# Will this change to a Trainium2 kernel pass its check?

The kernel runs 3 model parts in a row (unet, mamba780, pythia1b) on the 8 cores of one Trainium2 chip. It is written with Tile and Bass and kept as a source tree under src/, which a build step joins into one file. The check builds it, runs it in the instruction-level simulator with the race detector on, and compares the outputs with a reference. The source before the change passes.

## The change

~~~diff
--- a/src/unet/attend.py
+++ b/src/unet/attend.py
@@ -1,32 +1,35 @@
 from concourse import mybir
 from src.common import pe, softmax
 from src.common.tables import EXP, preload
-from src.unet import qkv
+from src.unet.qkv import Heads
 ALU = mybir.AluOpType
 UNITS = ((0, 0), (1, 0), (0, 1), (1, 1), (0, 2), (1, 2), (2, 0), (2, 1), (0, 3), (1, 3))
 SCORE, TURN, OUT, MIX = (0, 1, 2), (3, 4), (5, 6), 7
 N = len(UNITS)
+ON_DVE = (3, 5, 7, 9)
+ORDER = "V0 s0 s1 e0 s2 V1 e1 t0 V2 s3 e2 t1 V3 w0 Q e3 t2 s4 w1 A e4 t3 s5 w2 B e5 t4 w3 C s6 e6 t5 w4 s7 e7 t6 w5 s8 e8 t7 w6 s9 e9 t8 w7 t9 w8 w9"
 def run(k, n):
     nc, a = k.nc, k.arena
     T, A, V, bank, ident = nc.tensor, nc.scalar, nc.vector, a.bank, a["ident"]
-    kT, qT, kq3, q3, v = (a["un." + n] for n in ("kT", "qT", "kq3", "q3", "v"))
     p, pT, mix, total, nmax = (a["un." + n] for n in ("p", "pT", "mix", "sum", "nmax"))
     with k.sections.open("un.attend") as s:
         preload(k, EXP)
-        ready, rest = qkv.run(k, s, n)
-        s.act.hold(T, ready["qT"])
-        s.dve.hold(T, ready["kT"])
+        heads = Heads(k, s, n)
+        kT, qT, kq3, q3, v = heads.kT, heads.qT, heads.kq3, heads.q3, heads.v
         scored, highest, raised, turned, copied, mixed, scaled = ([0] * N for _ in range(7))
         def score(u):
             h, i = UNITS[u]
             if u >= 3:
                 s.act.hold(T, raised[u - 3])
             if h == 2:
-                s.aux.hold(T)
-                s.act.hold(T, ready["third"])
+                s.dve.hold(T, heads.shifted)
+            elif i < 2:
+                s.act.hold(T, heads.asked)
+                s.dve.hold(T, heads.keyed)
+            else:
+                s.dve.hold(T, heads.asked_rest)
             q, key = (q3[:, 128 * i : 128 * i + 128], kq3[0:64, :]) if h == 2 else (qT[64 * h : 64 * h + 64, 128 * i : 128 * i + 128], kT[64 * h : 64 * h + 64, :])
             scored[u] = s.pe.up(T.matmul(bank[SCORE[u % 3]][:, :], lhsT=q, rhs=key, start=True, stop=True))
-        def peak(u):
             s.pe.hold(V, scored[u])
             highest[u] = softmax.peak(nc, s, nmax[:, u : u + 1], bank[SCORE[u % 3]][:, :])
         def soften(u):
@@ -36,28 +39,29 @@
             raised[u] = softmax.power(nc, s, p[:, u % 3, :], bank[SCORE[u % 3]][:, :], nmax[:, u : u + 1], total[:, u : u + 1])
         def turn(u):
             s.act.hold(T, raised[u])
-            if u == 0:
-                s.dve.hold(T, ready["v"])
-                s.act.hold(T, ready["third"])
             if u >= 2:
-                s.act.hold(T, copied[u - 2])
+                line, count = copied[u - 2]
+                line.hold(T, count)
             half = a.half(TURN[u % 2])
             turned[u] = s.pe.up(pe.turn(T, half, (p[:, u % 3, 128 * r : 128 * r + 128] for r in range(4)), ident[:, :]))
-            s.pe.hold(A, turned[u])
+            line, e, copy = (s.dve, V, V.tensor_copy) if u in ON_DVE else (s.act, A, A.copy)
+            s.pe.hold(e, turned[u])
             if u >= 3:
-                s.pe.hold(A, mixed[u - 3])
-            copied[u] = s.act.up(A.copy(out=pT[:, u % 3, :], in_=half[:, 0:512]))
+                s.pe.hold(e, mixed[u - 3])
+            copied[u] = line, line.up(copy(out=pT[:, u % 3, :], in_=half[:, 0:512]))
         def weigh(u):
             h, i = UNITS[u]
-            s.act.hold(T, copied[u])
-            if u >= 2:
-                s.dve.hold(T, scaled[u - 2])
+            line, count = copied[u]
+            line.hold(T, count)
+            s.dve.hold(T, scaled[u - 2] if u >= 2 else heads.valued[3])
             out = bank[OUT[u % 2]][:, 0:64]
             mixed[u] = s.pe.up(pe.group(T, out, ((pT[:, u % 3, 128 * r : 128 * r + 128], v[:, r, 64 * h : 64 * h + 64]) for r in range(4))))
             s.act.hold(V, raised[u])
             softmax.inverse(nc, s, total[:, u : u + 1])
             s.pe.hold(V, mixed[u])
             scaled[u] = s.dve.up(V.tensor_scalar(out=mix[:, i, 64 * h : 64 * h + 64], in0=out, scalar1=total[:, u : u + 1], scalar2=None, op0=ALU.mult))
+            if u in after:
+                send(*after[u])
         def send(out, cols, tiles):
             s.dve.hold(T)
             half, n = a.half(MIX), out.shape[0]
@@ -66,28 +70,15 @@
             s.dve.done(out)
         pair, third = slice(0, 128), slice(128, 192)
         after = {3: (a["un.mixsa"], pair, (0, 1)), 5: (a["un.mixsb"], pair, (2,)), 7: (a["un.mixs3"], third, (0, 1)), 9: (a["un.mixsc"], pair, (3,))}
-        for u in (0, 1):
-            score(u)
-            peak(u)
-        soften(0)
-        ready["v"], ready["third"] = rest()
-        score(2)
-        peak(2)
-        for u in range(N + 1):
-            if u + 3 < N:
-                score(u + 3)
-                peak(u + 3)
-            if u + 1 < N:
-                soften(u + 1)
-            if u < N:
-                turn(u)
-            if u:
-                weigh(u - 1)
-                if u - 1 in after:
-                    send(*after[u - 1])
+        steps = {"s": score, "e": soften, "t": turn, "w": weigh, "V": heads.value}
+        pieces = {"Q": heads.rest, "A": lambda: heads.third(0), "B": lambda: heads.third(1), "C": heads.shift}
+        heads.first()
+        for step in ORDER.split():
+            pieces[step]() if step in pieces else steps[step[0]](int(step[1:]))
+        heads.owned()
         s.pe.owns(kT, qT, kq3, q3, v, ident)
-        s.act.owns(qT, kq3)
-        s.dve.owns(kT, v)
+        s.act.owns(qT)
+        s.dve.owns(kT, qT, kq3, q3, v)
         for c in (s.pe, s.act, s.dve):
             c.owns(p, pT, mix, total, nmax, *bank)
 
--- a/src/unet/norm.py
+++ b/src/unet/norm.py
@@ -81,18 +81,22 @@
         if on_act:
             return s.act, s.act.up(A.activation(out=out, in_=src, func=ACT.Silu if silu else ACT.Identity, bias=bias, scale=scale))
         return s.dve, s.dve.up(V.tensor_scalar(out=out, in0=src, scalar1=scale, scalar2=bias, op0=ALU.mult, op1=ALU.add))
-    for half, whole, parts in ((0, 3, ((3, 6), (6, 10))), (1, 0, ((0, 5), (5, 10)))):
-        for t in range(whole if silu else ROW):
-            done = affine(half, t, silu)
-            ready[half].append((s.act, edge()) if silu and t == 0 else done)
-        for lo, hi in parts if silu else ():
+    for t in range(0 if silu else ROW):
+        for half in (0, 1):
+            ready[half].append(affine(half, t, half and t % 3))
+    for half, whole, parts in ((0, 3, ((3, 6), (6, 10))), (1, 0, ((0, 5), (5, 10)))) if silu else ():
+        for t in range(whole):
+            done = affine(half, t, True)
+            ready[half].append(done if t else (s.act, edge()))
+        for lo, hi in parts:
             s.dve.hold(A, [affine(half, t, False)[1] for t in range(lo, hi)][-1])
             cols = H[:, lo:hi, PAD + 256 * half + half : PAD + 256 * half + 256]
             ready[half].extend([(s.act, s.act.up(A.activation(out=cols, in_=cols, func=ACT.Silu)))] * (hi - lo))
     every = [AB, H, *R[0], *R[1]]
     s.dve.owns(*every)
+    s.act.owns(AB, H, *R[not silu])
     if silu:
-        s.act.owns(AB, H, *R[0], mid)
+        s.act.owns(mid)
         s.dve.owns(mid)
     s.pe.owns(H)
     return ready
--- a/src/unet/plan.py
+++ b/src/unet/plan.py
@@ -5,7 +5,7 @@
         "vec", 0,
         ("un.g1", [80, 2], BF16), ("un.b1", [80, 2], BF16), ("un.g2", [80, 2], BF16), ("un.b2", [80, 2], BF16),
         ("un.g3", [80, 2], BF16), ("un.b3", [80, 2], BF16),
-        ("un.bq", [128, 1], BF16), ("un.bk", [128, 1], BF16), ("un.b3kq", [128, 1], BF16), ("un.colf", [128, 3], F32),
+        ("un.bq", [128, 1], BF16), ("un.bk", [128, 1], BF16), ("un.b3kq", [128, 1], BF16), ("un.colf", [128, 4], F32),
         ("un.cb1", [2, 160], BF16), ("un.cb2", [1, 160], BF16), ("un.bo", [1, 160], BF16), ("un.bv", [1, 192], BF16),
         ("un.st", [80, 4, 6], F32), ("un.mv", [80, 2], F32), ("un.gm", [80, 2], F32), ("un.ga", [80, 2], F32), ("un.var", [80, 1], F32), ("un.mid", [128, 5, 2], F32),
         *((f"un.ab{n}", [80, 4], F32) for n in "01"), *((f"un.AB{n}", [128, 5, 4], F32) for n in "01"),
--- a/src/unet/qkv.py
+++ b/src/unet/qkv.py
@@ -5,46 +5,56 @@
 from src.unet.config import EOF_SCALE, PAD, ROW
 ALU = mybir.AluOpType
 ACT = mybir.ActivationFunctionType
-def run(k, s, n):
-    nc, a = k.nc, k.arena
-    T, bank, A, V = nc.tensor, a.bank, nc.scalar, nc.vector
-    kT, qT, kq3, q3, v, col = a["un.kT"], a["un.qT"], a["un.kq3"], a["un.q3"], a["un.v"], a["un.colf"]
-    KQ3, KT, QT, VAL = bank[7], bank[0], bank[1], bank[2:6]
-    three, H, normed = ((KQ3, a["un.w3"]), (KT, a["un.wk2"]), (QT, a["un.wq2"])), a["un.H"], norm.apply(k, s, n, False)
-    def project(side, at_once):
-        made, order = [], [(n, t) for t in range(ROW) for n in range(3)]
-        for n, t in order if at_once else sorted(order):
-            acc, w = three[n]
-            line, count = normed[side][t]
-            if n == 0:
-                line.hold(T, count)
-            ins = T.matmul(acc[:, 256 * side : 256 * side + 256], lhsT=w[:, t, :], rhs=H[:, t, PAD + 256 * side : PAD + 256 * side + 256], start=t == 0, stop=t == ROW - 1)
-            if t == ROW - 1:
-                made.append(s.pe.up(ins))
-        return made
-    def value(i):
-        at = PAD + 128 * i
-        terms = [(a["ones"][0:1, 0:128], a["un.bv"][:, :])] + [(H[:, t, at : at + 128], a["un.wv2"][:, t, :]) for t in range(ROW)]
-        s.pe.hold(V, s.pe.up(group(T, VAL[i][:, 0:192], terms)))
-        return s.dve.up(V.tensor_copy(out=v[:, i, :], in_=VAL[i][:, 0:192]))
-    project(0, True)
-    value(0)
-    value(1)
-    made = project(1, False)
-    s.pe.hold(A, made[0])
-    s.act.up(A.activation(out=kq3[64:128, :], in_=KQ3[64:128, :], func=ACT.Identity, bias=col[64:128, 2:3], scale=EOF_SCALE))
-    s.pe.hold(V, made[1])
-    keyed = s.dve.up(V.tensor_scalar(out=kT[:, :], in0=KT[:, :], scalar1=col[:, 0:1], scalar2=None, op0=ALU.add))
-    s.pe.hold(A, made[2])
-    asked = s.act.up(A.activation(out=qT[:, :], in_=QT[:, :], func=ACT.Identity, bias=col[:, 1:2], scale=EOF_SCALE))
-    s.act.chain(A)
-    s.aux.up(A.dma_start(out=q3[:, :], in_=kq3[64:128, bass.ds(k.apid % 2 * 256, 256)]), 16)
-    s.pe.owns(a["un.wv2"], a["un.bv"], a["ones"], *(w for _, w in three))
-    s.act.owns(col)
-    s.aux.owns(kq3, q3)
-    s.dve.owns(col)
-    def rest():
-        last = [value(i) for i in (2, 3)][-1]
-        return last, s.act.up(A.activation(out=kq3[0:64, :], in_=KQ3[0:64, :], func=ACT.Identity, bias=col[0:64, 2:3], scale=1.0))
-    return {"qT": asked, "kT": keyed}, rest
+KEYS, FIRST, VALUE, REST = 3, 4, (5, 6), 7
+class Heads:
+    def __init__(self, k, s, n):
+        self.k, self.s, self.T, self.V, self.valued = k, s, k.nc.tensor, k.nc.vector, []
+        self.normed = norm.apply(k, s, n, False)
+        for name in ("kT", "qT", "kq3", "q3", "v", "H", "wk2", "wq2", "wv2", "w3", "colf"):
+            setattr(self, name, k.arena["un." + name])
+    def _times(self, out, w, first, last, tiles=range(ROW)):
+        for t in tiles:
+            ins = self.T.matmul(out, lhsT=w[:, t, :], rhs=self.H[:, t, PAD + first : PAD + last], start=t == 0, stop=t == ROW - 1)
+        return ins
+    def first(self):
+        k, s, A, col, bank = self.k, self.s, self.k.nc.scalar, self.colf, self.k.arena.bank
+        for t in range(ROW):
+            for half in (0, 1):
+                line, count = self.normed[half][t]
+                line.hold(self.T, count)
+            self._times(bank[KEYS][:, :], self.wk2, 0, 512, (t,))
+            ins = self._times(bank[FIRST][:, 0:256], self.wq2, 0, 256, (t,))
+        made = s.pe.up(ins)
+        s.pe.hold(A, made)
+        self.asked = s.act.up(A.activation(out=self.qT[:, 0:256], in_=bank[FIRST][:, 0:256], func=ACT.Identity, bias=col[:, 1:2], scale=EOF_SCALE))
+        s.pe.hold(self.V, made)
+        self.keyed = s.dve.up(self.V.tensor_scalar(out=self.kT[:, :], in0=bank[KEYS][:, :], scalar1=col[:, 0:1], scalar2=None, op0=ALU.add))
+    def value(self, i):
+        s, a, at, out = self.s, self.k.arena, PAD + 128 * i, self.k.arena.bank[VALUE[i % 2]][:, 0:192]
+        if i >= 2:
+            s.dve.hold(self.T, self.valued[i - 2])
+        terms = [(a["ones"][0:1, 0:128], a["un.bv"][:, :])] + [(self.H[:, t, at : at + 128], self.wv2[:, t, :]) for t in range(ROW)]
+        s.pe.hold(self.V, s.pe.up(group(self.T, out, terms)))
+        self.valued.append(s.dve.up(self.V.tensor_copy(out=self.v[:, i, :], in_=out)))
+    def rest(self):
+        s, acc = self.s, self.k.arena.bank[REST][:, 0:256]
+        s.pe.hold(self.V, s.pe.up(self._times(acc, self.wq2, 256, 512)))
+        self.asked_rest = s.dve.up(self.V.tensor_scalar(out=self.qT[:, 256:512], in0=acc, scalar1=EOF_SCALE, scalar2=self.colf[:, 1:2], op0=ALU.mult, op1=ALU.add))
+    def third(self, part):
+        s, acc, col = self.s, self.k.arena.bank[REST][:, :], self.colf
+        s.dve.hold(self.T, self.asked_rest)
+        ins = self._times(acc, self.w3, 0, 512, range(5 * part, 5 * part + 5))
+        if part:
+            s.pe.hold(self.V, s.pe.up(ins))
+            self.thirds = s.dve.up(self.V.tensor_scalar(out=self.kq3[:, :], in0=acc, scalar1=col[:, 3:4], scalar2=col[:, 2:3], op0=ALU.mult, op1=ALU.add))
+    def shift(self):
+        s, acc = self.s, self.k.arena.bank[REST]
+        s.dve.hold(self.T, self.thirds)
+        s.pe.hold(self.V, s.pe.up(self.T.matmul(acc[0:64, :], lhsT=self.k.arena["ident"][:, 64:128], rhs=self.kq3[:, :], start=True, stop=True)))
+        self.shifted = s.dve.up(self.V.tensor_copy(out=self.q3[:, :], in_=acc[0:64, bass.ds(self.k.vpid % 2 * 256, 256)]))
+    def owned(self):
+        s, a = self.s, self.k.arena
+        s.pe.owns(self.wv2, self.w3, self.wk2, self.wq2, a["un.bv"], a["ones"])
+        s.act.owns(self.colf)
+        s.dve.owns(self.colf)
 
--- a/src/unet/setup.py
+++ b/src/unet/setup.py
@@ -15,6 +15,8 @@
         s.dve.up(V.tensor_scalar_mul(col[:, 1:2], a["un.bq"][:, :], EOF_SCALE))
         s.dve.up(V.tensor_copy(out=col[0:64, 2:3], in_=kq[0:64, :]))
         s.dve.up(V.tensor_scalar_mul(col[64:128, 2:3], kq[64:128, :], EOF_SCALE))
+        s.dve.up(V.memset(col[0:64, 3:4], 1.0))
+        s.dve.up(V.memset(col[64:128, 3:4], EOF_SCALE))
         s.dve.owns(col, kq, a["un.bk"], a["un.bq"])
 def cut(k):
     nc, a = k.nc, k.arena
~~~

## Review

The diff rewrites src/unet/attend.py around Heads and ORDER, and only part of the file is in the hunks. This look asks what the old file holds between the hunks: which waits soften and send carry, and which bank each of them touches.

~~~text
$ cat -n src/unet/attend.py | sed -n '1,80p'
1	from concourse import mybir
2	from src.common import pe, softmax
3	from src.common.tables import EXP, preload
4	from src.unet import qkv
5	ALU = mybir.AluOpType
6	UNITS = ((0, 0), (1, 0), (0, 1), (1, 1), (0, 2), (1, 2), (2, 0), (2, 1), (0, 3), (1, 3))
7	SCORE, TURN, OUT, MIX = (0, 1, 2), (3, 4), (5, 6), 7
8	N = len(UNITS)
9	def run(k, n):
10	    nc, a = k.nc, k.arena
11	    T, A, V, bank, ident = nc.tensor, nc.scalar, nc.vector, a.bank, a["ident"]
12	    kT, qT, kq3, q3, v = (a["un." + n] for n in ("kT", "qT", "kq3", "q3", "v"))
13	    p, pT, mix, total, nmax = (a["un." + n] for n in ("p", "pT", "mix", "sum", "nmax"))
14	    with k.sections.open("un.attend") as s:
15	        preload(k, EXP)
16	        ready, rest = qkv.run(k, s, n)
17	        s.act.hold(T, ready["qT"])
18	        s.dve.hold(T, ready["kT"])
19	        scored, highest, raised, turned, copied, mixed, scaled = ([0] * N for _ in range(7))
20	        def score(u):
21	            h, i = UNITS[u]
22	            if u >= 3:
23	                s.act.hold(T, raised[u - 3])
24	            if h == 2:
25	                s.aux.hold(T)
26	                s.act.hold(T, ready["third"])
27	            q, key = (q3[:, 128 * i : 128 * i + 128], kq3[0:64, :]) if h == 2 else (qT[64 * h : 64 * h + 64, 128 * i : 128 * i + 128], kT[64 * h : 64 * h + 64, :])
28	            scored[u] = s.pe.up(T.matmul(bank[SCORE[u % 3]][:, :], lhsT=q, rhs=key, start=True, stop=True))
29	        def peak(u):
30	            s.pe.hold(V, scored[u])
31	            highest[u] = softmax.peak(nc, s, nmax[:, u : u + 1], bank[SCORE[u % 3]][:, :])
32	        def soften(u):
33	            s.dve.hold(A, highest[u])
34	            if u >= 3:
35	                s.pe.hold(A, turned[u - 3])
36	            raised[u] = softmax.power(nc, s, p[:, u % 3, :], bank[SCORE[u % 3]][:, :], nmax[:, u : u + 1], total[:, u : u + 1])
37	        def turn(u):
38	            s.act.hold(T, raised[u])
39	            if u == 0:
40	                s.dve.hold(T, ready["v"])
41	                s.act.hold(T, ready["third"])
42	            if u >= 2:
43	                s.act.hold(T, copied[u - 2])
44	            half = a.half(TURN[u % 2])
45	            turned[u] = s.pe.up(pe.turn(T, half, (p[:, u % 3, 128 * r : 128 * r + 128] for r in range(4)), ident[:, :]))
46	            s.pe.hold(A, turned[u])
47	            if u >= 3:
48	                s.pe.hold(A, mixed[u - 3])
49	            copied[u] = s.act.up(A.copy(out=pT[:, u % 3, :], in_=half[:, 0:512]))
50	        def weigh(u):
51	            h, i = UNITS[u]
52	            s.act.hold(T, copied[u])
53	            if u >= 2:
54	                s.dve.hold(T, scaled[u - 2])
55	            out = bank[OUT[u % 2]][:, 0:64]
56	            mixed[u] = s.pe.up(pe.group(T, out, ((pT[:, u % 3, 128 * r : 128 * r + 128], v[:, r, 64 * h : 64 * h + 64]) for r in range(4))))
57	            s.act.hold(V, raised[u])
58	            softmax.inverse(nc, s, total[:, u : u + 1])
59	            s.pe.hold(V, mixed[u])
60	            scaled[u] = s.dve.up(V.tensor_scalar(out=mix[:, i, 64 * h : 64 * h + 64], in0=out, scalar1=total[:, u : u + 1], scalar2=None, op0=ALU.mult))
61	        def send(out, cols, tiles):
62	            s.dve.hold(T)
63	            half, n = a.half(MIX), out.shape[0]
64	            s.pe.hold(V, s.pe.up(pe.turn(T, half, (mix[:, i, cols] for i in tiles), ident[:, :])))
65	            s.dve.up(V.tensor_copy(out=out[:, :], in_=half[0:n, 0 : 128 * len(tiles)]))
66	            s.dve.done(out)
67	        pair, third = slice(0, 128), slice(128, 192)
68	        after = {3: (a["un.mixsa"], pair, (0, 1)), 5: (a["un.mixsb"], pair, (2,)), 7: (a["un.mixs3"], third, (0, 1)), 9: (a["un.mixsc"], pair, (3,))}
69	        for u in (0, 1):
70	            score(u)
71	            peak(u)
72	        soften(0)
73	        ready["v"], ready["third"] = rest()
74	        score(2)
75	        peak(2)
76	        for u in range(N + 1):
77	            if u + 3 < N:
78	                score(u + 3)
79	                peak(u + 3)
80	            if u + 1 < N:
~~~

The old file shows that send (lines 61 to 66) waits on the dve line before pe.turn into half(MIX), MIX being 7, then copies on Vector. In the new ORDER, C follows w3, whose send uses that same bank 7, while the matmul of shift waits only on thirds. Where are hold, up, done, owns and half defined?

~~~text
$ grep -rnE 'def (hold|up|done|owns|half|chain|peak|power|inverse|turn|group|open|preload)\b|^class |\bvpid\b|\bapid\b' src
src/mamba/mix.py:7:def turn(k, s, m, soft, faded, fades):
src/mamba/layer.py:22:    rows.finish(k, s, k.vpid)
src/mamba/decay.py:42:def turn(k, s, ready):
src/pythia/load.py:22:def up(k, ins):
src/common/kit.py:5:class Kit:
src/common/kit.py:12:        self.pid, self.apid = nc.sync.partition_id(), nc.scalar.partition_id()
src/common/kit.py:13:        self.vpid, self.ppid = nc.vector.partition_id(), nc.gpsimd.partition_id()
src/common/arena.py:26:class Arena:
src/common/arena.py:42:    def half(self, i):
src/common/stream.py:3:class Stream:
src/common/stream.py:21:    def group(self, name, rows, queue=None):
src/common/tables.py:3:def preload(k, name):
src/common/order.py:6:class Count:
src/common/order.py:9:    def up(self, ins, by=1):
src/common/order.py:13:    def hold(self, engine, n=None):
src/common/order.py:17:    def owns(self, *tensors):
src/common/order.py:19:    def done(self, *tensors):
src/common/order.py:21:    def chain(self, engine):
src/common/order.py:23:class Section:
src/common/order.py:33:class Sections:
src/common/order.py:38:    def open(self, name):
src/common/columns.py:1:def turn(k, name, rows, count, cols, bank):
src/common/pe.py:1:def group(T, out, terms, first=True, last=True):
src/common/pe.py:6:def turn(T, half, tiles, ident, width=128, at=0):
src/common/softmax.py:4:def peak(nc, s, out, scores):
src/common/softmax.py:6:def power(nc, s, out, scores, low, total):
src/common/softmax.py:8:def inverse(nc, s, total):
src/unet/norm.py:9:class Rows:
src/unet/norm.py:12:    def turn(self, i):
src/unet/norm.py:105:        def turn(i, j):
src/unet/setup.py:21:    V, two, third = nc.vector, bass.ds(k.vpid % 2 * 64, 128), bass.ds((k.vpid + 1) % 2 * 128, 64)
src/unet/attend.py:29:        def peak(u):
src/unet/attend.py:37:        def turn(u):
src/unet/load.py:19:def half(k, ins, t, name, h, queue=None):
src/unet/qkv.py:41:    s.aux.up(A.dma_start(out=q3[:, :], in_=kq3[64:128, bass.ds(k.apid % 2 * 256, 256)]), 16)
src/build.py:43:class Module:
~~~

The grep placed hold, up, owns, done and chain in src/common/order.py lines 6 to 21 and half in src/common/arena.py line 42. This look asks whether hold with a count waits for exactly that count, and whether done or up adds a wait for PE.

~~~text
$ cat -n src/common/order.py | sed -n '1,60p'
1	from contextlib import contextmanager
2	SETS = 6
3	LINES = ("pe", "act", "dve", "pool", "aux")
4	def views(tensors):
5	    return [t[:] for t in {t.name: t for t in tensors}.values()]
6	class Count:
7	    def __init__(self, tc, name):
8	        self.sem, self.n, self.tensors, self.early = tc.alloc_semaphore(name), 0, [], {}
9	    def up(self, ins, by=1):
10	        ins.then_inc(self.sem, by)
11	        self.n += by
12	        return self.n
13	    def hold(self, engine, n=None):
14	        n = self.n if n is None else n
15	        if n > 0:
16	            engine.wait_ge(self.sem, n)
17	    def owns(self, *tensors):
18	        self.tensors += tensors
19	    def done(self, *tensors):
20	        self.early.setdefault(self.n, []).extend(tensors)
21	    def chain(self, engine):
22	        self.hold(engine)
23	class Section:
24	    def __init__(self, counts):
25	        for c in counts:
26	            c.n, c.tensors, c.early = 0, [], {}
27	        self.pe, self.act, self.dve, self.pool, self.aux = counts
28	        self.rows, self.values, self.sums = [], [], []
29	    def all_own(self, *tensors):
30	        for c in (self.pe, self.act, self.dve, self.pool, self.aux):
31	            if c.n:
32	                c.owns(*tensors)
33	class Sections:
34	    def __init__(self, tc):
35	        self.tc, self.turn = tc, 0
36	        self.sets = [[Count(tc, f"{line}{i}") for line in LINES] for i in range(SETS)]
37	    @contextmanager
38	    def open(self, name):
39	        counts = self.sets[self.turn % SETS]
40	        self.turn += 1
41	        done, s, nc = {}, Section(counts), self.tc.nc
42	        with self.tc.tile_critical(name=name, done=done):
43	            yield s
44	            for c, engine in zip(counts, (nc.tensor, nc.scalar, nc.vector, nc.gpsimd)):
45	                if c.n in c.early and c.tensors:
46	                    c.hold(engine)
47	                    c.up(engine.nop())
48	            for c in counts:
49	                for n, tensors in sorted({**c.early, **({c.n: c.early.get(c.n, []) + c.tensors} if c.n else {})}.items()):
50	                    done[(c.sem, n)] = views(tensors)
~~~

Alongside order.py, src/common/arena.py decides the placement. This look asks what bank and half(i) are, hence whether half(7) in send and bank[REST] in shift are the same PSUM bytes.

~~~text
$ cat -n src/common/arena.py | sed -n '1,60p'
1	from concourse import mybir
2	BF16 = mybir.dt.bfloat16
3	F32 = mybir.dt.float32
4	SIZE = {BF16: 2, F32: 4}
5	ZONES = {}
6	_cursor = 0
7	for _name, _bytes in (
8	    ("const", 6656),
9	    ("vec", 4608),
10	    ("keep", 12544),
11	    ("w1", 33792),
12	    ("w2", 9376),
13	    ("w3", 32768),
14	    ("kv", 24576),
15	    ("u", 88448),
16	):
17	    ZONES[_name] = (_cursor, _bytes)
18	    _cursor += _bytes
19	TOTAL = _cursor
20	BANKS = 8
21	def bytes_of(shape, dtype):
22	    n = SIZE[dtype]
23	    for d in shape[1:]:
24	        n *= d
25	    return (n + 31) // 32 * 32
26	class Arena:
27	    def __init__(self, nc):
28	        self.nc, self.t = nc, {}
29	        nc.alloc_sbuf_tensor("arena", [128, TOTAL], mybir.dt.uint8)
30	        self.base = nc.sbuf_base - TOTAL
31	        self.bank = [nc.alloc_psum_tensor(f"bank{i}", [128, 512], F32) for i in range(BANKS)]
32	    def pack(self, zone, start, *rows):
33	        first, room = ZONES[zone]
34	        for name, shape, dtype in rows:
35	            assert name not in self.t, name
36	            self.t[name] = self.nc.alloc_sbuf_tensor_at(name.replace(".", "_"), list(shape), dtype, offset=self.base + first + start)
37	            start += bytes_of(shape, dtype)
38	            assert start <= room, f"{name} ends at {start} of {room} bytes in zone {zone}"
39	        return start
40	    def __getitem__(self, name):
41	        return self.t[name]
42	    def half(self, i):
43	        return self.bank[i][:, :].bitcast(BF16)
~~~

The grep also placed group and turn in src/common/pe.py lines 1 and 6. This look asks whether turn writes rows 0 to 63 of the half it is given and whether it carries a wait of its own.

~~~text
$ cat -n src/common/pe.py | sed -n '1,20p'
1	def group(T, out, terms, first=True, last=True):
2	    terms = list(terms)
3	    for n, (lhs, rhs) in enumerate(terms):
4	        ins = T.matmul(out, lhsT=lhs, rhs=rhs, start=first and n == 0, stop=last and n == len(terms) - 1)
5	    return ins
6	def turn(T, half, tiles, ident, width=128, at=0):
7	    for n, tile in enumerate(tiles):
8	        ins = T.transpose(out=half[0 : tile.shape[1], at + width * n : at + width * n + tile.shape[0]], in_=tile, identity=ident)
9	    return ins
~~~

order.py lines 13 to 16 emit one wait_ge for the given count. arena.py lines 31 and 43 make half(7) a view of bank 7, and pe.py line 8 has no wait. The hazards are bank 7 between send and shift, H readiness, scheduling of the sections, colf size and wait cycles. Do lines 50 to 102 of src/unet/norm.py, part of which the diff reorders, put each wait after its increment?

~~~text
$ cat -n src/unet/norm.py | sed -n '50,102p'
50	        dve.hold(A)
51	        s.act.up(A.activation(out=var[:, :], in_=var[:, :], func=ACT.Ln))
52	        s.act.chain(A)
53	        s.act.up(A.activation(out=var[:, :], in_=var[:, :], func=ACT.Exp, scale=-0.5))
54	        dve.up(V.tensor_scalar(out=ga[:, :], in0=gain[:, :], scalar1=mean, scalar2=None, op0=ALU.mult))
55	        dve.chain(V)
56	        s.act.hold(V)
57	        dve.up(V.tensor_scalar(out=ab[:, 0:2], in0=gain[:, :], scalar1=var[:, 0:1], scalar2=None, op0=ALU.mult))
58	        dve.up(V.scalar_tensor_tensor(out=ab[:, 2:4], in0=ga[:, :], scalar=var[:, 0:1], in1=bias[:, :], op0=ALU.mult, op1=ALU.subtract, reverse1=True))
59	        dve.done(ab)
60	        turned = [a.bank[b] for b in TURN]
61	        s.pe.owns(self.src, a["gmix"], a["ident"], mv, mix, *turned)
62	        s.act.owns(var)
63	        dve.owns(st, mv, gm, ga, var, gain, bias, mix, *turned)
64	def apply(k, s, n, silu):
65	    nc, a = k.nc, k.arena
66	    A, V, H, AB, mid = nc.scalar, nc.vector, a["un.H"], a[f"un.AB{n}"], a["un.mid"]
67	    R = [[a[f"un.R{n}{half}{j}"] for j in (0, 1)] for half in (0, 1)]
68	    ready = ([], [])
69	    def edge():
70	        for j in (0, 1):
71	            s.dve.up(V.tensor_tensor(out=mid[:, :, j : j + 1], in0=R[1][j][:, :, 0:1], in1=AB[:, :, j : j + 1], op=ALU.mult))
72	        s.dve.chain(V)
73	        s.dve.up(V.tensor_tensor(out=mid[:, :, :], in0=mid[:, :, :], in1=AB[:, :, 2:4], op=ALU.add))
74	        s.dve.hold(A)
75	        return s.act.up(A.activation(out=H[:, :, PAD + 256 : PAD + 257], in_=mid[:, :, :].rearrange("p g j -> p (g j)").unsqueeze(2), func=ACT.Silu))
76	    def affine(half, t, on_act):
77	        g, j = divmod(t, 2)
78	        first = half if silu else 0
79	        out, src = H[:, t, PAD + 256 * half + first : PAD + 256 * half + 256], R[half][j][:, g, first:256]
80	        scale, bias = AB[:, g, j : j + 1], AB[:, g, 2 + j : 3 + j]
81	        if on_act:
82	            return s.act, s.act.up(A.activation(out=out, in_=src, func=ACT.Silu if silu else ACT.Identity, bias=bias, scale=scale))
83	        return s.dve, s.dve.up(V.tensor_scalar(out=out, in0=src, scalar1=scale, scalar2=bias, op0=ALU.mult, op1=ALU.add))
84	    for half, whole, parts in ((0, 3, ((3, 6), (6, 10))), (1, 0, ((0, 5), (5, 10)))):
85	        for t in range(whole if silu else ROW):
86	            done = affine(half, t, silu)
87	            ready[half].append((s.act, edge()) if silu and t == 0 else done)
88	        for lo, hi in parts if silu else ():
89	            s.dve.hold(A, [affine(half, t, False)[1] for t in range(lo, hi)][-1])
90	            cols = H[:, lo:hi, PAD + 256 * half + half : PAD + 256 * half + 256]
91	            ready[half].extend([(s.act, s.act.up(A.activation(out=cols, in_=cols, func=ACT.Silu)))] * (hi - lo))
92	    every = [AB, H, *R[0], *R[1]]
93	    s.dve.owns(*every)
94	    if silu:
95	        s.act.owns(AB, H, *R[0], mid)
96	        s.dve.owns(mid)
97	    s.pe.owns(H)
98	    return ready
99	def first(k, n):
100	    nc, a = k.nc, k.arena
101	    T, A, V, ident = nc.tensor, nc.scalar, nc.vector, a["ident"]
102	    with k.sections.open("un.norm1") as s:
~~~

The grep for definitions listed softmax.peak, power and inverse in src/common/softmax.py, which the new score, soften and weigh call. This look asks whether those functions add a wait for the tensor engine that could order shift after the copy of send.

~~~text
$ cat -n src/common/softmax.py | sed -n '1,15p'
1	from concourse import mybir
2	ALU = mybir.AluOpType
3	ACT = mybir.ActivationFunctionType
4	def peak(nc, s, out, scores):
5	    return s.dve.up(nc.vector.tensor_reduce(out=out, in_=scores, axis=mybir.AxisListType.X, op=ALU.max, negate=True))
6	def power(nc, s, out, scores, low, total):
7	    return s.act.up(nc.scalar.activation(out=out, in_=scores, func=ACT.Exp, bias=low, scale=1.0, accum_out=total))
8	def inverse(nc, s, total):
9	    s.dve.up(nc.vector.reciprocal(out=total, in_=total))
10	    s.dve.chain(nc.vector)
~~~

order.py line 42 opens the section with tc.tile_critical, and the lines read so far do not say whether that block adds waits of its own. This look asks where the libraries define it.

~~~text
$ grep -rnE tile_critical lib/concourse
(library or docs, not printed)
~~~

The diff widens un.colf from 3 to 4 columns and takes over the tensors named in Heads. Where do all uses of un.colf, un.kT, un.qT, un.kq3, un.q3 and un.v stand in src/, and which sizes do they have there?

~~~text
$ grep -rnE 'un\.(colf|kT|qT|kq3|q3|v|mixsa|mixsb|mixsc|mixs3)"' src
src/unet/layer.py:28:    gather(tc, pair("a"), pair("b"), [(third, a["un.mixs3"][:, :], slots, None)], pair("c"))
src/unet/setup.py:11:    col, kq = a["un.colf"], a["un.b3kq"]
src/unet/plan.py:8:        ("un.bq", [128, 1], BF16), ("un.bk", [128, 1], BF16), ("un.b3kq", [128, 1], BF16), ("un.colf", [128, 3], F32),
src/unet/plan.py:33:        ("un.kT", [128, POS], BF16), ("un.qT", [128, POS], BF16), ("un.kq3", [128, POS], BF16), ("un.q3", [64, 256], BF16),
src/unet/plan.py:34:        ("un.v", [128, 4, 192], BF16), ("un.p", [128, 3, POS], BF16),
src/unet/plan.py:39:        ("un.mixsa", [128, 256], BF16), ("un.mixsb", [128, 128], BF16), ("un.mixsc", [128, 128], BF16), ("un.mixs3", [64, 256], BF16),
src/unet/attend.py:68:        after = {3: (a["un.mixsa"], pair, (0, 1)), 5: (a["un.mixsb"], pair, (2,)), 7: (a["un.mixs3"], third, (0, 1)), 9: (a["un.mixsc"], pair, (3,))}
src/unet/qkv.py:11:    kT, qT, kq3, q3, v, col = a["un.kT"], a["un.qT"], a["un.kq3"], a["un.q3"], a["un.v"], a["un.colf"]
~~~

norm.py line 66 to 98 put each increment before its wait, and softmax.py lines 4 to 10 name no tensor engine wait. The grep placed tile_critical in lib/concourse/tile_rust.pyi line 849. Does its documentation say that the block orders instructions inside its body, which would close the bank 7 hazard?

~~~text
$ cat -n lib/concourse/tile_rust.pyi | sed -n '845,915p'
(library or docs, not printed)
~~~

The grep placed kT, qT, kq3, q3 and v in src/unet/plan.py lines 33 and 34, q3 having 64 rows, and the mix outputs in line 39. Which zones do these tiles, H and the R tiles share, and does the longer life of H in the new order collide with p, pT or v?

~~~text
$ cat -n src/unet/plan.py | sed -n '1,58p'
1	from src.common.arena import BF16, F32
2	from src.unet.config import CH, HALF, PAD, POS, ROW, STEP, TAPS, TILES
3	def place(a):
4	    a.pack(
5	        "vec", 0,
6	        ("un.g1", [80, 2], BF16), ("un.b1", [80, 2], BF16), ("un.g2", [80, 2], BF16), ("un.b2", [80, 2], BF16),
7	        ("un.g3", [80, 2], BF16), ("un.b3", [80, 2], BF16),
8	        ("un.bq", [128, 1], BF16), ("un.bk", [128, 1], BF16), ("un.b3kq", [128, 1], BF16), ("un.colf", [128, 3], F32),
9	        ("un.cb1", [2, 160], BF16), ("un.cb2", [1, 160], BF16), ("un.bo", [1, 160], BF16), ("un.bv", [1, 192], BF16),
10	        ("un.st", [80, 4, 6], F32), ("un.mv", [80, 2], F32), ("un.gm", [80, 2], F32), ("un.ga", [80, 2], F32), ("un.var", [80, 1], F32), ("un.mid", [128, 5, 2], F32),
11	        *((f"un.ab{n}", [80, 4], F32) for n in "01"), *((f"un.AB{n}", [128, 5, 4], F32) for n in "01"),
12	        ("un.sum", [128, 10], F32), ("un.nmax", [128, 10], F32),
13	    )
14	    end = a.pack(
15	        "u", 0,
16	        *((f"un.w{n}{h}", [128, TAPS, ROW // 2, 160], BF16) for n in "12" for h in "ab"),
17	        *((f"un.w{n}", [128, ROW, STEP], BF16) for n in "kqv"), ("un.w3", [128, ROW, 128], BF16),
18	        ("un.wo", [128, 8, 160], BF16), ("un.wo3", [64, 4, 160], BF16),
19	        ("un.x", [128, 4, 160], BF16), ("un.y", [128, 4, 160], BF16), ("un.x1", [128, 4, 160], BF16),
20	        *((f"un.hs{n}{i}", [HALF, 256], BF16) for n in "01" for i in range(TILES)),
21	        ("un.H", [128, ROW, POS + 2 * PAD], BF16), *((f"un.R0{h}{j}", [128, ROW // 2, 256], BF16) for h in "01" for j in "01"),
22	    )
23	    turned = end
24	    end = a.pack("u", end, *((f"un.R1{h}{j}", [128, ROW // 2, 256], BF16) for h in "01" for j in "01"))
25	    a.pack("u", turned, *((f"un.rows{i}", [128, CH], BF16) for i in range(TILES)))
26	    a.pack("u", 9600, *((f"un.w{n}2", [128, ROW, w], BF16) for n, w in (("k", 128), ("q", 128), ("v", 192))))
27	    a.pack(
28	        "u", 0,
29	        ("un.mixalla", [128, 8, 256], BF16), ("un.mixallb", [128, 8, 128], BF16), ("un.mixallc", [128, 8, 128], BF16), *((f"un.y0s{i}", [128, 160], BF16) for i in range(4)),
30	    )
31	    a.pack(
32	        "u", turned,
33	        ("un.kT", [128, POS], BF16), ("un.qT", [128, POS], BF16), ("un.kq3", [128, POS], BF16), ("un.q3", [64, 256], BF16),
34	        ("un.v", [128, 4, 192], BF16), ("un.p", [128, 3, POS], BF16),
35	    )
36	    a.pack(
37	        "u", end,
38	        ("un.pT", [128, 3, POS], BF16), ("un.mix", [128, 4, 192], BF16),
39	        ("un.mixsa", [128, 256], BF16), ("un.mixsb", [128, 128], BF16), ("un.mixsc", [128, 128], BF16), ("un.mixs3", [64, 256], BF16),
40	        ("un.mixall3", [64, 4, POS], BF16),
41	    )
42	    a.pack("keep", 0, *((f"y0.{i}", [128, 1536], BF16) for i in range(4)))
~~~

tile_rust.pyi gave a signature without prose, so ordering inside the body stays undecided. plan.py lines 21 to 35 place H ahead of the R1, kT and v region, so H is clear of them; lines 33 and 34 overlay R1. This look asks whether docs/ states who orders accesses inside a tile_critical body.

~~~text
$ grep -rnE 'tile_critical.*(order|sync|wait|semaphore|inside|body)|(order|sync|wait|semaphore|inside|body).*tile_critical' docs
(library or docs, not printed)
~~~

Line 118 of docs/trainium-docs/programming-models/02-tile.md answers the question: Tile adds no waits between instructions of a tile_critical body, so the waits written in attend.py and qkv.py are what orders bank 7. Is the copy of send(3) on Vector then left unordered with the matmul of shift on the tensor engine, and does the detector report it?

## Verdict

1. The change moves the projections into Heads. Bank 7 is now both REST (rest, third, shift) and MIX (send).
2. Before, bank 7 held KQ3. turn(0) waited for ready["third"] (attend.py:39-41), ahead of each send, and no projection followed a send.
3. Now weigh(3) ends in send(3), and ORDER puts C (shift) directly after w3. send waits for the dve line so far (attend.py:62), which includes thirds; PE then transposes into half(7), and Vector waits for PE and copies half[0:128, 0:256] out (lines 64-65).
4. shift holds PE for thirds, a count below that of this copy and already met, then writes bank[7][0:64, :]. arena.py:43 makes half(7) the same bank, so bytes 0 to 511 of rows 0 to 63 overlap. hold waits for the given count (order.py:13-16), and Tile adds none between instructions of the body. The copy into un.mixsa and the matmul are unordered: the detector should fire.
5. Wait cycles: the waits of attend.py and the new qkv.py name counts raised earlier in ORDER; norm.py:76-91 does too. Closed.
6. Size: bytes_of (arena.py:21-25) rounds 12 and 16 bytes to 32, so un.colf keeps its place. Closed.
7. H and the kT region: plan.py:21-35 overlays R1, not H; first() waits for both halves of H before PE, and qT and kT wait for PE. Closed.
8. Open: the register slice of PSUM in shift, likely accepted; waits for the section in other files were not read.

Forecast: data race.

## The check

~~~text
tile_stack_unet_mamba780_pythia1b.py: 45 modules, 1899 lines
E   concourse.bass_interp.WorkerRaceCondition: Worker process crashed during simulation: 1 (exit code 1), 2 (exit code 1), 3 (exit code 1), 4 (exit code 1), 5 (exit code 1), 6 (exit code 1), 7 (exit code 1), 8 (exit code 1)
E   Worker 1 raised bass_rust.PsumBankConflict: PSUM bank conflict (core 0): DVE READ(bank7) and the earlier PE WRITE(bank7) both use PSUM bank 7, partitions 0-31, and nothing orders them: the earlier instruction is PE instruction #526 and engine DVE is only synchronized with PE instructions through #525. Two engines may not access one 2048-byte PSUM bank within the same 32-partition quadrant at the same time, reads included and whether or not their bytes overlap (here partitions 0-63 on PE and 0-127 on DVE): the bank is one single-ported RAM per partition and the hardware does not arbitrate. On trn2 the NEFF runs to completion and NRT reports TRAINIUM_NC_ERROR_TYPE_PSUM_COLLISION (NRT_EXEC_COMPLETED_WITH_ERR, code 1004), a colliding read can return corrupted data and a colliding Activation or DVE write is mostly dropped; measured for every pairing of a PE write, an Activation read or write and a DVE read or write in one block, clean across quadrants and across banks. Order the two with a semaphore wait, or put them on different banks. (neuron-cc's scheduler fences such pairs, in a p
E   Prior Instruction I-1528 :  PE Matmult wait:S[dve2]>=35 out=[dt.float32@bank7_set:[[512, 64], [1, 512]]] in=[dt.bfloat16@timed_kernel/un_kq3_189_set:[[512, 128], [1, 512]], dt.bfloat16@timed_kernel/ident_102_set+64:[[128, 128], [1, 64]]] start_tensor_calc=True stop_tensor_calc=True tile_size=(128, 64) tile_position=(0, 0)  update:S[pe2]++1 layer=timed_kernel
E   Current Instruction I-1526 : DVE TensorCopy wait:S[pe2]>=26 out=[dt.bfloat16@timed_kernel/un_mixsa_195_set:[[256, 128], [1, 256]]] in=[dt.bfloat16@bank7_set:[[1024, 128], [1, 256]]]  update:S[dve2]++1 layer=timed_kernel
E   Prior WRITE AP: PhysicalAccessPattern(ap=[[512, 64], [1, 512]], offset=0, dtype=dt.float32, dynamic_ap_info=None, memref='bank7', memsetref='bank7_set', shape_register=None, bass_ap=None)
E   Current READ AP: PhysicalAccessPattern(ap=[[1024, 128], [1, 256]], offset=0, dtype=dt.bfloat16, dynamic_ap_info=None, memref='bank7', memsetref='bank7_set', shape_register=None, bass_ap=None)
E   Prior Instruction Traceback:
E     File "test_sim_stack_unet_mamba780_pythia1b.py", line 1161, in test_tile_stack_unet_mamba780_pythia1b
E       _rtest()
E     File "test_sim_stack_unet_mamba780_pythia1b.py", line 867, in test_tile_stack_unet_mamba780_pythia1b
E       _ret = tile_stack_unet_mamba780_pythia1b_kernel(tc, ins, outs)
E     File "src/main.py:16, in tile_stack_unet_mamba780_pythia1b_kernel
E       schedule__run(tc, ins, outs)
E     File "src/schedule.py:57, in schedule__run
E       unet_layer__attention(k)
E     File "src/unet/layer.py:25, in unet_layer__attention
E       unet_attend__run(k, 0)
E     File "src/unet/attend.py:77, in unet_attend__run
E       pieces[step]() if step in pieces else steps[step[0]](int(step[1:]))
E     File "src/unet/qkv.py:53, in shift
E       s.pe.hold(self.V, s.pe.up(self.T.matmul(acc[0:64, :], lhsT=self.k.arena["ident"][:, 64:128], rhs=self.kq3[:, :], start=True, stop=True)))
E   Current Instruction Traceback:
E     File "test_sim_stack_unet_mamba780_pythia1b.py", line 1161, in test_tile_stack_unet_mamba780_pythia1b
E       _rtest()
E     File "test_sim_stack_unet_mamba780_pythia1b.py", line 867, in test_tile_stack_unet_mamba780_pythia1b
E       _ret = tile_stack_unet_mamba780_pythia1b_kernel(tc, ins, outs)
E     File "src/main.py:16, in tile_stack_unet_mamba780_pythia1b_kernel
E       schedule__run(tc, ins, outs)
E     File "src/schedule.py:57, in schedule__run
E       unet_layer__attention(k)
E     File "src/unet/layer.py:25, in unet_layer__attention
E       unet_attend__run(k, 0)
E     File "src/unet/attend.py:77, in unet_attend__run
E       pieces[step]() if step in pieces else steps[step[0]](int(step[1:]))
E     File "src/unet/attend.py:64, in weigh
E       send(*after[u])
E     File "src/unet/attend.py:69, in send
E       s.dve.up(V.tensor_copy(out=out[:, :], in_=half[0:n, 0 : 128 * len(tiles)]))
E   (The other workers' errors are in this exception's `raised`, and on stderr.)
1 failed
~~~

## Finding the cause

The detector reports a PSUM bank conflict on bank 7 between the matmul of shift (src/unet/qkv.py line 53) and the copy of send (src/unet/attend.py line 69). The PE wait is on dve2 at 35. Does a wait for the whole dve line so far in shift order the two and let the kernel pass?

The message names PsumBankConflict on bank 7: PE instruction I-1528, the matmul of shift (qkv.py:53), waits for dve2 >= 35, the count in thirds; DVE instruction I-1526, the copy of send into un.mixsa (attend.py:69), waits for pe2 >= 26 and reads the same bank. ORDER has w3 before C, and weigh(3) ends in send(3). That send raises dve once more, after thirds, with its copy. The matmul of shift waits only for the older count, which the wait at the start of send already covered, so PE writes partitions 0 to 63 while DVE may still read the transposes. The change set this off by placing C after w3 on shared bank 7 with the line s.dve.hold(self.T, self.thirds).

~~~diff
--- a/src/unet/qkv.py
+++ b/src/unet/qkv.py
@@ -49,7 +49,7 @@
             self.thirds = s.dve.up(self.V.tensor_scalar(out=self.kq3[:, :], in0=acc, scalar1=col[:, 3:4], scalar2=col[:, 2:3], op0=ALU.mult, op1=ALU.add))
     def shift(self):
         s, acc = self.s, self.k.arena.bank[REST]
-        s.dve.hold(self.T, self.thirds)
+        s.dve.hold(self.T)
         s.pe.hold(self.V, s.pe.up(self.T.matmul(acc[0:64, :], lhsT=self.k.arena["ident"][:, 64:128], rhs=self.kq3[:, :], start=True, stop=True)))
         self.shifted = s.dve.up(self.V.tensor_copy(out=self.q3[:, :], in_=acc[0:64, bass.ds(self.k.vpid % 2 * 256, 256)]))
     def owned(self):
~~~

The matmul of shift now waits for the latest dve count, which is that of the copy in send(3) and includes thirds. The conflict on bank 7 should go, no wait cycle should arise because that copy depends on earlier PE work, and the kernel likely passes. The register slice of PSUM in shift remains the unproved part.

~~~text
tile_stack_unet_mamba780_pythia1b.py: 45 modules, 1899 lines
Relative error of output 0 in the simulator: 3.826e-03
Relative error of output 1 in the simulator: 5.786e-03
Relative error of output 2 in the simulator: 6.755e-03
1 passed
~~~

## Why

In src/unet/attend.py, ORDER runs C directly after w3, and weigh(3) ends in send, whose Vector copy reads bank 7 into un.mixsa. The matmul of shift in src/unet/qkv.py writes partitions 0 to 63 of bank 7, but it waited only for the count in thirds (dve2 at 35), raised before that copy. The check reported PsumBankConflict between these two instructions. With the single line changed to s.dve.hold(self.T), which waits for the latest dve count and so includes the copy, the check passed.

In the source before the change (send) and in the version that passed (send and shift), these tensor engine writes to bank 7 came after a wait covering the bank's last read by another engine; in the failing version, the count awaited by shift predated that read.

Read before the verdict: src/unet/attend.py:1-80, src/common/order.py:1-60, src/common/arena.py:1-60, src/common/pe.py:1-20, src/unet/norm.py:50-102, src/common/softmax.py:1-15, lib/concourse/tile_rust.pyi:845-915, src/unet/plan.py:1-58.
